# Will this change to a Trainium2 kernel pass its check?

The kernel runs 3 model parts in a row (gptneo, difft, gpt2xl) on the 8 cores of one Trainium2 chip. It is written with Tile and Bass and kept as a source tree under src/, which a build step joins into one file. The check builds it, runs it in the instruction-level simulator with the race detector on, and compares the outputs with a reference. The source before the change passes.

## The change

~~~diff
--- a/src/common/consts.py
+++ b/src/common/consts.py
@@ -12,7 +12,8 @@
     nc.gpsimd.affine_select(out=far[:], in_=far[:], pattern=[[1, 128]], compare_op=ALU.is_ge, fill=NEG, base=-1, channel_multiplier=-1)
     ones = pool.new("c.ones", [128, 128], F32)
     nc.vector.memset(ones[:], 1.0)
+    nc.vector.memset(pool.new("c.eps", [128, 1], F32)[:], ctx.eps)
     ones16 = pool.new("c.ones16", [128, 128], BF16)
     nc.vector.memset(ones16[:], 1.0)
-BUFFERS = {"c.ident": 256, "c.causal": 256, "c.far": 256, "c.ones": 512, "c.ones16": 256}
+BUFFERS = {"c.ident": 256, "c.causal": 256, "c.far": 256, "c.ones": 512, "c.eps": 4, "c.ones16": 256}
 
--- a/src/common/ctx.py
+++ b/src/common/ctx.py
@@ -7,7 +7,7 @@
     def __init__(self, tc, ins, outs):
         self.tc, self.nc, self.ins, self.outs = tc, tc.nc, ins, outs
         self.pid = tc.nc.partition_id()
-        self.turn = 0
+        self.turn, self.act_set, self.eps = 0, None, 1e-5
         self.ex = {}
     def open(self, stack, buffers, order, plans):
         tc, self.plans = self.tc, plans
--- a/src/common/norm.py
+++ b/src/common/norm.py
@@ -16,10 +16,8 @@
     full, rest = divmod(count, 128)
     k1 = full + bool(rest) if k1 is None else k1
     return [(128, slice(k0, min(k1, full)))] + ([(rest, slice(full, full + 1))] if rest and k1 > full else [])
-def rsqrt_of(ctx, sums, count, eps, n):
-    v = ctx.small.tile([128, n], F32, name="var", tag="var", bufs=2)
-    ctx.nc.vector.tensor_scalar(out=v[:], in0=sums, scalar1=1.0 / count, scalar2=eps, op0=ALU.mult, op1=ALU.add)
-    return rsqrt(ctx, v[:])
+def rsqrt_of(ctx, sums, count, eps):
+    return rsqrt(ctx, sums, eps, 1.0 / count)
 def mean_of(ctx, x16, count, n, plus=None):
     mean = ctx.small.tile([128, n], F32, name="mean", tag="mean", bufs=2)
     sums = column_sums(ctx, x16, count, n)
@@ -39,7 +37,7 @@
     for p, ks in parts(count):
         nc.scalar.activation(out=sq[0:p, ks, :], in_=c[0:p, ks, :], func=ACTF.Square)
     yield True
-    r = rsqrt_of(ctx, column_sums(ctx, sq, count, n), count, eps, n)
+    r = rsqrt_of(ctx, column_sums(ctx, sq, count, n), count, eps)
     scaled = ctx.sums.tile([128, k, n], F32, name="scaled", tag="scaled")
     for piece in range(out.pieces):
         k0, k1 = out.span(piece)
--- a/src/common/rsqrt.py
+++ b/src/common/rsqrt.py
@@ -1,17 +1,15 @@
-from concourse import mybir
-from src.common.types import ALU, F32
-MAGIC = 0x5F1FFFF9
-STEPS = ((0.703952253, 0.703952253 * 2.38924456), (0.5, 1.5))
-def rsqrt(ctx, v, name="rsqrt"):
-    nc, (p, n) = ctx.nc, v.shape
+from src.common.types import ACTF, F32
+LN_EXP = "natural_log_exp_and_others"
+def use_ln_exp(ctx):
+    if ctx.act_set != LN_EXP:
+        ctx.nc.scalar.preload_act_table_set(LN_EXP)
+        ctx.act_set = LN_EXP
+def rsqrt(ctx, v, eps, scale=1.0, name="rsqrt"):
+    p, n = v.shape
+    use_ln_exp(ctx)
     y = ctx.small.tile([128, n], F32, name=name, tag=name, bufs=2)[0:p, :]
-    t = ctx.small.tile([128, n], F32, name=name + "_t", tag=name + "_t", bufs=2)[0:p, :]
-    bits = t.bitcast(mybir.dt.int32)
-    nc.vector.tensor_scalar(out=bits, in0=v.bitcast(mybir.dt.int32), scalar1=1, scalar2=None, op0=ALU.logical_shift_right)
-    nc.vector.tensor_scalar(out=y.bitcast(mybir.dt.int32), in0=bits, scalar1=-1, scalar2=MAGIC, op0=ALU.mult, op1=ALU.add)
-    for slope, top in STEPS:
-        nc.vector.tensor_tensor(out=t, in0=y, in1=y, op=ALU.mult)
-        nc.vector.scalar_tensor_tensor(out=t, in0=t, scalar=-slope, in1=v, op0=ALU.mult, op1=ALU.mult)
-        nc.vector.scalar_tensor_tensor(out=y, in0=t, scalar=top, in1=y, op0=ALU.add, op1=ALU.mult)
+    ctx.nc.scalar.activation(out=y, in_=v, func=ACTF.Ln, bias=ctx.arena["c.eps"][0:p, :], scale=scale)
+    assert eps == ctx.eps
+    ctx.nc.scalar.activation(out=y, in_=y, func=ACTF.Exp, scale=-0.5)
     return y
 
--- a/src/common/softmax.py
+++ b/src/common/softmax.py
@@ -1,8 +1,10 @@
+from src.common.rsqrt import use_ln_exp
 from src.common.types import ACTF, ALU, AXIS, BF16
 def exp_rows(ctx, scores, name="exps", width=512):
     nc, (rows, n) = ctx.nc, scores.shape
     top, total = ctx.tiny("row_max"), ctx.tiny("row_sum")
     nc.vector.tensor_reduce(out=top[0:rows, :], in_=scores, axis=AXIS.X, op=ALU.max, negate=True)
+    use_ln_exp(ctx)
     e = ctx.work.tile([128, width], BF16, name=name, tag=name, bufs=4)
     nc.scalar.activation(out=e[0:rows, 0:n], in_=scores, func=ACTF.Exp, bias=top[0:rows, :], scale=1.0, accum_out=total[0:rows, :])
     inv = ctx.tiny("row_inv")
--- a/src/common/stream.py
+++ b/src/common/stream.py
@@ -6,15 +6,15 @@
         self.behind = None
     def gate(self, arrival):
         self.behind = arrival
-    def load(self, tile, pieces):
+    def load(self, tile, pieces, queues=None):
         tc, sem = self.ctx.tc, self.sems[self.next % RING]
         self.next += 1
         with tc.tile_critical(name=f"load_{self.next}", done={(sem, 16 * len(pieces)): [tile[:]]}):
             if self.behind:
                 self.ctx.nc.sync.wait_ge(*self.behind)
                 self.behind = None
-            for out, in_ in pieces:
-                self.ctx.nc.sync.dma_start(out=out, in_=in_).then_inc(sem, 16)
+            for n, (out, in_) in enumerate(pieces):
+                (queues[n % len(queues)] if queues else self.ctx.nc.sync).dma_start(out=out, in_=in_).then_inc(sem, 16)
 class Panels:
     def __init__(self, ctx, name, rows, cols, per, dtype, part=128):
         self.per, self.rows, self.part, self.cols = per, rows, part, cols
--- a/src/common/vectors.py
+++ b/src/common/vectors.py
@@ -5,7 +5,8 @@
         rows = sum(-(-v.shape[0] // 128) for _, v in vectors)
         assert rows <= 128
         stage = self.stage = ctx.arena.new(f"{name}.rows", [128, 128], BF16)
-        nc.gpsimd.memset(stage[:], 0.0)
+        if any(v.shape[0] % 128 for _, v in vectors):
+            nc.gpsimd.memset(stage[:], 0.0)
         row = 0
         for key, v in vectors:
             full, rest = divmod(v.shape[0], 128)
--- a/src/difft/attn.py
+++ b/src/difft/attn.py
@@ -31,7 +31,7 @@
             nc.tensor.matmul(m, lhsT=turned[u][:, j, :], rhs=v[:, j, :], start=j == 0, stop=j == keys - 1)
         sq, total = ctx.work.tile([128, VE], BF16, name="mix_sq", tag="mix_sq", bufs=1), ctx.tiny("mix_ss")
         nc.scalar.activation(out=sq[:], in_=m, func=ACTF.Square, accum_out=total[:])
-        r = rsqrt_of(ctx, total[:], VE, EPS, 1)
+        r = rsqrt_of(ctx, total[:], VE, EPS)
         nc.vector.tensor_scalar_mul(out=r, in0=r, scalar1=OUT_SCALE)
         mixed[u] = ctx.work.tile([128, 2, E], BF16, name="mixn", tag="mixn")
         nc.vector.scalar_tensor_tensor(out=mixed[u][:].rearrange("p h e -> p (h e)"), in0=m, scalar=r, in1=a["d.gh"][:], op0=ALU.mult, op1=ALU.mult)
--- a/src/difft/ffn.py
+++ b/src/difft/ffn.py
@@ -10,6 +10,7 @@
         f, is_up = m
         if not is_up:
             gates[f] = ctx.work.tile([128, 384], F32, name="silu", tag="silu")
+            ctx.act_set = None
             ctx.nc.scalar.activation(out=gates[f][:, 0:n], in_=bank, func=ACTF.Silu)
         else:
             ctx.nc.vector.tensor_tensor(out=hid[:, f, :], in0=bank, in1=gates[f][:, 0:n], op=ALU.mult)
--- a/src/difft/load.py
+++ b/src/difft/load.py
@@ -1,3 +1,4 @@
+from src.common.rsqrt import use_ln_exp
 from src.common.stream import Panels
 from src.common.types import ACTF, ALU, AXIS, BF16, F32
 from src.common.vectors import Columns
@@ -32,6 +33,7 @@
     pairs = lam[:].rearrange("p (m two) e -> p m two e", two=2)
     nc.vector.tensor_tensor(out=prod[:], in0=pairs[:, :, 0, :], in1=pairs[:, :, 1, :], op=ALU.mult)
     nc.vector.tensor_reduce(out=dots[:], in_=prod[:], axis=AXIS.X, op=ALU.add)
+    use_ln_exp(ctx)
     nc.scalar.activation(out=dots[:], in_=dots[:], func=ACTF.Exp)
     cut = arena.new("d.cut", [128, 1], F32)
     nc.vector.tensor_tensor(out=cut[:], in0=dots[:, 0:1], in1=dots[:, 1:2], op=ALU.subtract)
--- a/src/gpt2xl/config.py
+++ b/src/gpt2xl/config.py
@@ -14,8 +14,8 @@
     "x.cols": (91 * 4, "g.qa", "end"),
     "x.cols.rows": (256, "load", "g.qa"),
     "x.mask": (4, "load", "x.a"),
-    "x.raw": (RAW * STAGE * 512, "g.ob", "g.fa"),
-    "x.kT": (2 * B * PITCH * 2, "g.fa", "x.a"),
+    "x.raw": (RAW * STAGE * 512, "load", "g.ob"),
+    "x.kT": (2 * B * PITCH * 2, "g.qb", "x.a"),
     "x.v": (B * 256 * 2, "d.fa", "x.a"),
     "x.qz": (6 * ZPITCH * 2, "d.fa", "x.a"),
     "x.x3": (SLOTS * 2, "d.qb", "x.a"),
--- a/src/gpt2xl/ffn.py
+++ b/src/gpt2xl/ffn.py
@@ -9,6 +9,7 @@
     hid, w, outs = a.new("x.hid", [128, KF, B], BF16), ctx.xw["up"], blocks(HID)
     def done(f, bank):
         n = bank.shape[0]
+        ctx.act_set = None
         ctx.nc.scalar.activation(out=hid[0:n, f, :], in_=bank, func=ACTF.Gelu_apprx_tanh, bias=ctx.x("b_up", f)[0:n, :], scale=1.0)
     width = dict(outs)
     yield from weights_still(ctx, outs, range(KD), lambda k, f: w(k)[:, f * 128 : f * 128 + width[f]], sequences(ctx.ex["x.h1"]), B, done)
--- a/src/gpt2xl/load.py
+++ b/src/gpt2xl/load.py
@@ -47,7 +47,7 @@
                 _past(ctx, raw, "gpt2xl_k_past", b + RAW * STAGE)
             yield True
 def values(ctx):
-    ctx.nc.gpsimd.memset(ctx.arena.new("x.qz", [128, 2, 3, ZPITCH], BF16)[:], 0.0)
+    ctx.nc.vector.memset(ctx.arena.new("x.qz", [128, 2, 3, ZPITCH], BF16)[:], 0.0)
     ctx.xv = []
     for b in range(0, B, STAGE):
         ctx.xv.append(ctx.arena.piece("x.v", b * 512, [128, STAGE, 4, 64], BF16))
--- a/src/gpt2xl/oproj.py
+++ b/src/gpt2xl/oproj.py
@@ -7,7 +7,7 @@
     nc, count = ctx.nc, 0
     sums = ctx.ex[name]
     send = sums.parts[0]
-    nc.gpsimd.memset(send[:], 0.0)
+    nc.vector.memset(send[:], 0.0)
     for part in (range(0, 10), range(10, KD)):
         bank = ctx.mm()
         view = bank[:, 0 : len(part) * B].rearrange("p (d b) -> p d b", b=B)
--- a/src/gptneo/ffn.py
+++ b/src/gptneo/ffn.py
@@ -6,6 +6,7 @@
     n = tokens(c)
     hid = ctx.arena.new(f"g.hid.{c}", [128, KF, n], BF16)
     def done(f, bank):
+        ctx.act_set = None
         ctx.nc.scalar.activation(out=hid[:, f, :], in_=bank, func=ACTF.Gelu_apprx_tanh, bias=ctx.g("b_up", f), scale=1.0)
     yield from weights_still(ctx, [(f, 128) for f in range(KF)], range(KD), lambda k, f: ctx.gw["up"](k)[:, f * 128 : (f + 1) * 128], ctx.ex[f"g.h1.{c}"], n, done, lead=3, pieces=2)
 def down(ctx, c):
--- a/src/gptneo/load.py
+++ b/src/gptneo/load.py
@@ -7,7 +7,7 @@
 def rows(ctx):
     own = ctx.arena.new("g.own", [80, D], BF16)
     x = ctx.ins["gptneo_x"].rearrange("(g r i) d -> g r i d", g=5, r=8)
-    ctx.stream.load(own, [(own[g * 16 : g * 16 + 16, :], x[g, ctx.mine(1, 1), :, :].rearrange("r i d -> (r i) d")) for g in range(5)])
+    ctx.stream.load(own, [(own[g * 16 : g * 16 + 16, :], x[g, ctx.mine(1, 1), :, :].rearrange("r i d -> (r i) d")) for g in range(5)], (ctx.nc.sync, ctx.nc.scalar))
 def _panels(ctx, name, rows, cols, per, src):
     w = ctx.gw[name] = Panels(ctx, f"g.w{name}", rows, cols, per, BF16)
     w.load(ctx.stream, [(slice(0, cols), ctx.ins[src])])
@@ -16,8 +16,8 @@
     for n in ("k", "q", "v"):
         _panels(ctx, n, D, HEADS * E, 8, f"gptneo_w_{n}")
 def weights2(ctx):
-    ctx.stream.gate(ctx.ex["g.h0.b"].exchange.arrived[1])
     _panels(ctx, "o", HEADS * E, D, 2, "gptneo_w_o")
+def weights3(ctx):
     _panels(ctx, "up", D, HID, 4, "gptneo_w_up")
     _panels(ctx, "dn", HID, D, 2, "gptneo_w_down")
 def columns(ctx):
--- a/src/gptneo/qkv.py
+++ b/src/gptneo/qkv.py
@@ -8,13 +8,13 @@
 def layer_norm(ctx):
     nc, a = ctx.nc, ctx.arena
     x, xn = a["g.own"], a.new("g.xn", [80, D], BF16)
-    stats, mv, var = (t[0:80, :] for t in (ctx.tiny("bn", 24), ctx.tiny("mv", 2), ctx.tiny("ln_var")))
+    stats, mv = (t[0:80, :] for t in (ctx.tiny("bn", 24), ctx.tiny("mv", 2)))
     for j in range(4):
         nc.vector.bn_stats(out=stats[:, 6 * j : 6 * j + 6], in_=x[:, 512 * j : 512 * j + 512])
     nc.vector.bn_aggr(out=mv, in_=stats.rearrange("p (j s) -> p j s", j=4))
-    nc.vector.tensor_scalar_add(out=var, in0=mv[:, 1:2], scalar1=EPS)
-    nc.vector.tensor_scalar(out=xn[:], in0=x[:], scalar1=mv[:, 0:1], scalar2=rsqrt(ctx, var), op0=ALU.subtract, op1=ALU.mult)
+    nc.vector.tensor_scalar(out=xn[:], in0=x[:], scalar1=mv[:, 0:1], scalar2=rsqrt(ctx, mv[:, 1:2], EPS), op0=ALU.subtract, op1=ALU.mult)
     banks = [turn(ctx, [xn[:, (k + j) * 128 : (k + j + 1) * 128] for j in range(8)], 80, 128) for k in range(0, KD, 8)]
+    ctx.g1.turn()
     for c in CHUNKS:
         n, s0 = slots(c), CHUNKS[c][0] * OWN
         for piece, bank in enumerate(banks):
--- a/src/schedule.py
+++ b/src/schedule.py
@@ -9,13 +9,14 @@
     g_load.rows(c)
     consts.make(c)
     g_load.columns(c)
+    g_qkv.layer_norm(c)
+    g_load.weights1(c)
     g_load.more_columns(c)
     d_load.small(c)
-    c.g1.turn()
-    g_qkv.layer_norm(c)
-    g_load.weights1(c)
     x_load.small(c)
+    c.stream.gate(c.ex["g.h0.b"].exchange.arrived[1])
     g_load.weights2(c)
+    x_load.first_keys(c)
 def prepare(c):
     c.g.turn()
     yield True
@@ -27,19 +28,19 @@
 def g_qa(c):
     weave(g_qkv.qkv(c, "a"), (prepare(c), 4, 1))
 def g_qb(c):
-    weave(g_qkv.qkv(c, "b"), (chain(g_attn.attention(c, "a"), g_oproj.project(c, "a")), 1, 1))
+    weave(g_qkv.qkv(c, "b"), (chain(g_attn.attention(c, "a"), g_oproj.project(c, "a")), 1, 0.8), (x_load.keys(c), 2, 1.3))
+    g_load.weights3(c)
 def g_ob(c):
-    x_load.first_keys(c)
-    weave(g_attn.attention(c, "b"), (g_oproj.middle(c, "a"), 3, 1.5))
+    weave(g_attn.attention(c, "b"), (g_oproj.middle(c, "a"), 1, 1.5))
     run(g_oproj.project(c, "b"))
 def g_fa(c):
-    weave(chain(g_ffn.up(c, "a"), g_ffn.down(c, "a")), (x_load.keys(c), 1, 2.4), (g_oproj.middle(c, "b"), 7, 2.5), (g_finish.sums(c, "a"), 25, 4))
+    weave(chain(g_ffn.up(c, "a"), g_ffn.down(c, "a")), (g_oproj.middle(c, "b"), 7, 2.5), (g_finish.sums(c, "a"), 25, 4))
 def g_ub(c):
     d_load.weights1(c)
     weave(g_ffn.up(c, "b"), (g_finish.finish(c, "a"), 5, 1), (d_qkv.qkv(c, "a"), 11, 1.5))
 def g_db(c):
     d_load.weights2(c)
-    weave(g_ffn.down(c, "b"), (chain(d_attn.attention(c, "a"), d_oproj.project(c, "a")), 1, 1.2), (g_finish.sums(c, "b"), 9, 4), (d_oproj.middle(c, "a"), 15, 1))
+    weave(g_ffn.down(c, "b"), (chain(d_attn.attention(c, "a"), d_oproj.project(c, "a")), 1, 1.2), (d_oproj.middle(c, "a"), 14, 1), (g_finish.sums(c, "b"), 9, 4))
 def d_fa(c):
     x_load.values(c)
     weave(chain(d_ffn.up(c, "a"), d_ffn.down(c, "a")), (g_finish.finish(c, "b"), 1, 3))
~~~

## Review

The diff makes the memset of stage in src/common/vectors.py conditional and moves ctx.g1.turn() from src/schedule.py into src/gptneo/qkv.py, behind the banks list. Which lines of src/ define or call turn, and which define the Columns objects?

~~~text
$ grep -rnE 'turn\(|Columns\(|def turn|psum|space=|\.g1\b' src
src/gptneo/attn.py:23:    def turn_probs(u):
src/gptneo/attn.py:26:        evac(ctx, pT[:, 0:keys, :], turn(ctx, [probs[u][:, j * 128 : (j + 1) * 128] for j in range(keys)], 128, 128))
src/gptneo/load.py:24:    ctx.g1 = Columns(ctx, "g.cols1", [(n, ctx.ins[f"gptneo_{n}"]) for n in ("g_a", "b_a")], ctx.nc.scalar)
src/gptneo/load.py:26:    ctx.g = Columns(ctx, "g.cols", [(n, ctx.ins[f"gptneo_{n}"]) for n in ("b_o", "g_m", "b_m", "b_down", "b_up")], ctx.nc.scalar)
src/gptneo/load.py:31:        bank = turn(ctx, [own[:, (k + j) * 128 : (k + j + 1) * 128] for j in range(8)], 80, 128)
src/gptneo/qkv.py:17:    banks = [turn(ctx, [xn[:, (k + j) * 128 : (k + j + 1) * 128] for j in range(8)], 80, 128) for k in range(0, KD, 8)]
src/gptneo/qkv.py:22:            nc.vector.tensor_tensor(out=part[:], in0=bank[:, :, s0 : s0 + n], in1=spread(ctx.g1("g_a")[:, k : k + 8], n), op=ALU.mult)
src/gptneo/qkv.py:23:            nc.vector.tensor_tensor(out=ctx.ex[f"g.h0.{c}"].own(piece)[:], in0=part[:], in1=spread(ctx.g1("b_a")[:, k : k + 8], n), op=ALU.add)
src/gptneo/qkv.py:42:            rows = turn(ctx, [vT[:, j * 128 : (j + 1) * 128] for j in range(g)], 128, 128)
src/schedule.py:14:    c.g1.turn()
src/schedule.py:20:    c.g.turn()
src/schedule.py:26:    c.x.turn()
src/schedule.py:59:    turns = [o.turn(c.arena[y], o.width) for o, y in zip(c.out, ("g.y.a", "g.y.b", "d.y.a"))]
src/schedule.py:70:    run(y1.turn(c.arena["d.y.b"], y1.width))
src/schedule.py:73:    run(y2.turn(c.arena["x.y"], y2.width))
src/common/transpose.py:1:def turn(ctx, blocks, rows, cols):
src/common/ctx.py:19:        self.psum = {
src/common/ctx.py:20:            "mm": stack.enter_context(tc.psum_pool(name="ps_mm", bufs=3)),
src/common/ctx.py:21:            "tp": stack.enter_context(tc.psum_pool(name="ps_tp", bufs=2)),
src/common/ctx.py:22:            "at": stack.enter_context(tc.psum_pool(name="ps_at", bufs=2)),
src/common/ctx.py:23:            "st": stack.enter_context(tc.psum_pool(name="ps_st", bufs=1)),
src/common/ctx.py:26:        return self.psum[kind].tile([128, 512], F32, name=f"bank_{kind}", tag=kind)
src/common/ctx.py:28:        return self.psum["tp"].tile([128, 1024], BF16, name="bank_tp", tag="tp")
src/common/output.py:10:    def turn(self, y, count):
src/common/output.py:13:            bank = turn(self.ctx, [y[:, k, :] for k in blocks], 128, self.n)
src/common/output.py:18:            evac(self.ctx, self.rows[:, count - rest : count], turn(self.ctx, [y[0:rest, count // 128, :]], rest, self.n)[:, 0, :])
src/common/vectors.py:19:    def turn(self):
src/difft/attn.py:24:    def turn_probs(u):
src/difft/attn.py:27:        evac(ctx, turned[u][:, 0:keys, :], turn(ctx, [probs[u][:, j * 128 : (j + 1) * 128] for j in range(keys)], 128, 128))
src/difft/attn.py:38:    def turn_mix(u):
src/difft/attn.py:39:        evac(ctx, mixT[:, :, u[0] * 128 : (u[0] + 1) * 128], turn(ctx, [mixed[u][:, h, :] for h in range(2)], 128, E))
src/difft/load.py:20:    ctx.d = Columns(ctx, "d.cols", [(n, ins[f"difft_{n}"]) for n in ("g_a", "g_m")], nc.scalar)
src/difft/load.py:30:    ctx.d.turn()
src/difft/qkv.py:39:            view = turn(ctx, [turned[:, h, :] for h in range(4)], 128, E)
src/gpt2xl/attn.py:26:        evac(ctx, pT[:], turn(ctx, [e[:, 0:PAST]], 2 * B, 128)[:, 0, :])
src/gpt2xl/load.py:26:    ctx.x = Columns(ctx, "x.cols", own + [(n, ins[f"gpt2xl_{n}"]) for n in ("g_a", "b_a", "b_o", "g_m", "b_m", "b_down", "b_up")], ctx.nc.sync)
src/gpt2xl/load.py:44:            bank = turn(ctx, [raw[:, j, 2 * pair : 2 * pair + 2, :].rearrange("p h e -> p (h e)") for j in range(STAGE)], 128, 128)
~~~

The grep showed turn in src/common/transpose.py:1, Columns.turn in src/common/vectors.py:19, and a pool tp with bufs=2 at src/common/ctx.py:21. Which bank does Columns.turn take, and how many rows of stage does it read, including any that the conditional memset leaves unwritten?

~~~text
$ cat -n src/common/vectors.py | sed -n '1,40p'
1	from src.common.types import BF16, F32
2	class Columns:
3	    def __init__(self, ctx, name, vectors, queue):
4	        nc, self.at, self.ctx, self.name = ctx.nc, {}, ctx, name
5	        rows = sum(-(-v.shape[0] // 128) for _, v in vectors)
6	        assert rows <= 128
7	        stage = self.stage = ctx.arena.new(f"{name}.rows", [128, 128], BF16)
8	        nc.gpsimd.memset(stage[:], 0.0)
9	        row = 0
10	        for key, v in vectors:
11	            full, rest = divmod(v.shape[0], 128)
12	            if full:
13	                queue.dma_start(out=stage[row : row + full, :], in_=v[0 : full * 128].rearrange("(r c) -> r c", c=128))
14	            if rest:
15	                queue.dma_start(out=stage[row + full : row + full + 1, 0:rest], in_=v[full * 128 : full * 128 + rest].rearrange("(r c) -> r c", r=1))
16	            self.at[key] = (row, full + bool(rest))
17	            row += full + bool(rest)
18	        self.rows = rows
19	    def turn(self):
20	        ctx, rows = self.ctx, self.rows
21	        bank = ctx.tp()
22	        ctx.nc.tensor.transpose(bank[:, 0:rows], self.stage[0:rows, :], ctx.arena["c.ident"][0:rows, 0:rows])
23	        self.tile = ctx.arena.new(self.name, [128, rows], F32)
24	        ctx.nc.vector.tensor_copy(out=self.tile[:], in_=bank[:, 0:rows])
25	    def __call__(self, key, k=None):
26	        row, n = self.at[key]
27	        return self.tile[:, row : row + n] if k is None else self.tile[:, row + k : row + k + 1]
~~~

Columns.turn takes one ctx.tp() bank and transposes stage[0:rows], which full vectors cover, so the dropped memset leaves no read row unwritten. The moved g1.turn is the open risk. How does layer_norm use its two banks after the place where the diff inserts ctx.g1.turn()?

~~~text
$ cat -n src/gptneo/qkv.py | sed -n '1,50p'
1	from src.common.evac import evac
2	from src.common.matmul import weights_still
3	from src.common.norm import spread
4	from src.common.rsqrt import rsqrt
5	from src.common.transpose import turn
6	from src.common.types import ALU, BF16, F32
7	from src.gptneo.config import CHUNKS, D, E, EPS, HEADS, KD, OWN, SCALE, T, slots, tokens
8	def layer_norm(ctx):
9	    nc, a = ctx.nc, ctx.arena
10	    x, xn = a["g.own"], a.new("g.xn", [80, D], BF16)
11	    stats, mv, var = (t[0:80, :] for t in (ctx.tiny("bn", 24), ctx.tiny("mv", 2), ctx.tiny("ln_var")))
12	    for j in range(4):
13	        nc.vector.bn_stats(out=stats[:, 6 * j : 6 * j + 6], in_=x[:, 512 * j : 512 * j + 512])
14	    nc.vector.bn_aggr(out=mv, in_=stats.rearrange("p (j s) -> p j s", j=4))
15	    nc.vector.tensor_scalar_add(out=var, in0=mv[:, 1:2], scalar1=EPS)
16	    nc.vector.tensor_scalar(out=xn[:], in0=x[:], scalar1=mv[:, 0:1], scalar2=rsqrt(ctx, var), op0=ALU.subtract, op1=ALU.mult)
17	    banks = [turn(ctx, [xn[:, (k + j) * 128 : (k + j + 1) * 128] for j in range(8)], 80, 128) for k in range(0, KD, 8)]
18	    for c in CHUNKS:
19	        n, s0 = slots(c), CHUNKS[c][0] * OWN
20	        for piece, bank in enumerate(banks):
21	            k, part = 8 * piece, ctx.sums.tile([128, 8, n], F32, name="ln_part", tag="centred")
22	            nc.vector.tensor_tensor(out=part[:], in0=bank[:, :, s0 : s0 + n], in1=spread(ctx.g1("g_a")[:, k : k + 8], n), op=ALU.mult)
23	            nc.vector.tensor_tensor(out=ctx.ex[f"g.h0.{c}"].own(piece)[:], in0=part[:], in1=spread(ctx.g1("b_a")[:, k : k + 8], n), op=ALU.add)
24	            ctx.ex[f"g.h0.{c}"].send(piece)
25	def qkv(ctx, c):
26	    a, n, g = ctx.arena, tokens(c), len(CHUNKS[c])
27	    t0 = CHUNKS[c][0] * 128
28	    if c == "a":
29	        a.new("g.kT", [128, HEADS, T], BF16)
30	        a.new("g.v", [128, 5, HEADS * E], BF16)
31	    qT = a.new(f"g.qT.{c}", [128, HEADS, n], BF16)
32	    def done(m, bank):
33	        what, h = m
34	        view = bank.rearrange("p (r g i) -> p r g i", r=8, g=g)
35	        if what == "v":
36	            vT = ctx.work.tile([128, n], BF16, name="vT", tag="vT")
37	            out = vT[:]
38	        else:
39	            out = a["g.kT"][:, h, t0 : t0 + n] if what == "k" else qT[:, h, :]
40	        evac(ctx, out.rearrange("p (g r i) -> p r g i", r=8, g=g), view, scale=SCALE if what == "q" else None)
41	        if what == "v":
42	            rows = turn(ctx, [vT[:, j * 128 : (j + 1) * 128] for j in range(g)], 128, 128)
43	            evac(ctx, a["g.v"][:, CHUNKS[c][0] : CHUNKS[c][0] + g, h * E : (h + 1) * E], rows)
44	    outs = [((what, h), 128) for what, h in (("k", 0), ("q", 0), ("k", 1), ("q", 1), ("v", 0), ("v", 1))]
45	    yield from weights_still(ctx, outs, range(KD), lambda k, m: ctx.gw[m[0]](k)[:, m[1] * E : (m[1] + 1) * E], ctx.ex[f"g.h0.{c}"], n, done, lead=2, pieces=2)
~~~

The two tp banks of layer_norm are the ones that src/gptneo/qkv.py:17 collects; ctx.tp and its pool lie near src/common/ctx.py:19-28. What size and count of slots does tp have?

~~~text
$ cat -n src/common/ctx.py | sed -n '1,60p'
1	import concourse.bass as bass
2	from src.common.arena import Arena
3	from src.common.exchange import Mesh
4	from src.common.stream import Stream
5	from src.common.types import BF16, F32
6	class Ctx:
7	    def __init__(self, tc, ins, outs):
8	        self.tc, self.nc, self.ins, self.outs = tc, tc.nc, ins, outs
9	        self.pid = tc.nc.partition_id()
10	        self.turn = 0
11	        self.ex = {}
12	    def open(self, stack, buffers, order, plans):
13	        tc, self.plans = self.tc, plans
14	        self.small = stack.enter_context(tc.sbuf_pool(name="small", bufs=4))
15	        self.work = stack.enter_context(tc.sbuf_pool(name="work", bufs=2))
16	        self.sums = stack.enter_context(tc.sbuf_pool(name="sums", bufs=1))
17	        self.arena = Arena(stack.enter_context(tc.sbuf_pool(name="arena", bufs=1)), buffers, order)
18	        self.stream, self.mesh = Stream(self), Mesh(self)
19	        self.psum = {
20	            "mm": stack.enter_context(tc.psum_pool(name="ps_mm", bufs=3)),
21	            "tp": stack.enter_context(tc.psum_pool(name="ps_tp", bufs=2)),
22	            "at": stack.enter_context(tc.psum_pool(name="ps_at", bufs=2)),
23	            "st": stack.enter_context(tc.psum_pool(name="ps_st", bufs=1)),
24	        }
25	    def mm(self, kind="mm"):
26	        return self.psum[kind].tile([128, 512], F32, name=f"bank_{kind}", tag=kind)
27	    def tp(self):
28	        return self.psum["tp"].tile([128, 1024], BF16, name="bank_tp", tag="tp")
29	    def tiny(self, name, cols=1):
30	        return self.small.tile([128, cols], F32, name=name, tag=name)
31	    def mine(self, step, count):
32	        return bass.ds(self.pid * step, count)
~~~

qkv.py:20-23 read every bank of the list in both chunks after line 17, and ctx.py:21 gives tp two slots. Where does turn in src/common/transpose.py, found in the first grep, take its banks: from the same tp slots?

~~~text
$ cat -n src/common/transpose.py | sed -n '1,12p'
1	def turn(ctx, blocks, rows, cols):
2	    assert len(blocks) * rows <= 1024
3	    view = ctx.tp()[0:cols, 0 : len(blocks) * rows].rearrange("p (b r) -> p b r", r=rows)
4	    for b, block in enumerate(blocks):
5	        ctx.nc.tensor.transpose(view[:, b, :], block, ctx.arena["c.ident"][0:rows, 0:rows])
6	    return view
~~~

The open point is a third tile of tag tp, asked for while two earlier ones at ctx.py:21 still have reads to come at qkv.py:22. Where in lib/concourse is a slot of a pool released, and what happens when no slot is free?

~~~text
$ grep -rnE 'deadlock|Deadlock|released|use after|slot_release|release_slot|def tile\(' lib/concourse
(library or docs, not printed)
~~~

Other hazards the diff opens include the earlier lifetimes of x.raw and x.kT, the moved gate, and weights3. Which lines of src/ place these regions, and which lines set or name the arrived semaphores and the phases of the order?

~~~text
$ grep -rnE '"(load|end|[gdx]\.(qa|qb|ob|fa|ub|db|qa))"|arrived|first_keys|ORDER|x\.raw|x\.kT' src
src/main.py:12:    last = schedule.ORDER[-1]
src/main.py:13:    buffers = {**gptneo.BUFFERS, **difft.BUFFERS, **gpt2xl.BUFFERS, **{n: (size, "load", last) for n, size in consts.BUFFERS.items()}}
src/main.py:15:        ctx.open(stack, buffers, schedule.ORDER, {**gptneo.EXCHANGES, **difft.EXCHANGES, **gpt2xl.EXCHANGES})
src/gptneo/config.py:10:_AT = {"a": dict(sum="g.fa", o1="g.ob", dn1="g.ub", qkv="g.qa", att="g.qb", o="g.qb", mid="g.ob", up="g.fa", dn="g.fa", fin="g.ub", out="d.ub", out1="d.db"),
src/gptneo/config.py:11:       "b": dict(sum="g.db", o1="g.fa", dn1="d.fa", qkv="g.qb", att="g.ob", o="g.ob", mid="g.fa", up="g.ub", dn="g.db", fin="d.fa", out="d.ub", out1="d.db")}
src/gptneo/config.py:15:    "g.wq": (KD * HEADS * E * 2, "load", "g.qb"),
src/gptneo/config.py:16:    "g.wk": (KD * HEADS * E * 2, "load", "g.qb"),
src/gptneo/config.py:17:    "g.wv": (KD * HEADS * E * 2, "load", "g.qb"),
src/gptneo/config.py:18:    "g.wo": (HEADS * D * 2, "load", "g.ob"),
src/gptneo/config.py:19:    "g.wup": (KD * HID * 2, "load", "g.ub"),
src/gptneo/config.py:20:    "g.wdn": (KF * D * 2, "load", "g.db"),
src/gptneo/config.py:21:    "g.cols1": (32 * 4, "load", "load"),
src/gptneo/config.py:22:    "g.cols1.rows": (256, "load", "load"),
src/gptneo/config.py:23:    "g.cols.rows": (256, "load", "g.qa"),
src/gptneo/config.py:24:    "g.cols": (72 * 4, "g.qa", "d.fa"),
src/gptneo/config.py:25:    "g.kT": (HEADS * T * 2, "g.qa", "g.ob"),
src/gptneo/config.py:26:    "g.v": (5 * HEADS * E * 2, "g.qa", "g.ob"),
src/gptneo/config.py:27:    "g.xT": (KD * 80 * 4, "g.qa", "g.fa"),
src/gptneo/config.py:28:    "g.xmean": (80 * 4, "g.qa", "g.fa"),
src/gptneo/config.py:29:    "g.own": (D * 2, "load", "g.qa"),
src/gptneo/config.py:30:    "g.xn": (D * 2, "load", "g.qa"),
src/gptneo/config.py:31:    **_per_chunk("h0s", lambda c: KD * slots(c) * 2, "load", "g.qb"),
src/gptneo/config.py:32:    **_per_chunk("h0", lambda c: KD * tokens(c) * 2, "load", "qkv"),
src/gptneo/load.py:19:    ctx.stream.gate(ctx.ex["g.h0.b"].exchange.arrived[1])
src/schedule.py:32:    x_load.first_keys(c)
src/schedule.py:55:    c.stream.gate(c.ex["d.h1.b"].exchange.arrived[1])
src/schedule.py:79:    ("load", ("g.h0.a", "g.h0.b"), lambda c: start(c)),
src/schedule.py:80:    ("g.qa", (), lambda c: g_qa(c)),
src/schedule.py:81:    ("g.qb", ("g.o.a",), lambda c: g_qb(c)),
src/schedule.py:82:    ("g.ob", ("g.h1.a", "g.o.b"), lambda c: g_ob(c)),
src/schedule.py:83:    ("g.fa", ("g.h1.b", "g.d.a"), lambda c: g_fa(c)),
src/schedule.py:84:    ("g.ub", ("d.h0.a",), lambda c: g_ub(c)),
src/schedule.py:85:    ("g.db", ("g.d.b", "d.o.a", "d.h1.a"), lambda c: g_db(c)),
src/schedule.py:86:    ("d.fa", ("d.h0.b", "d.d.a"), lambda c: d_fa(c)),
src/schedule.py:87:    ("d.qb", ("x.h0",), lambda c: d_qb(c)),
src/schedule.py:90:    ("d.ub", ("x.h1", "d.d.b"), lambda c: d_ub(c)),
src/schedule.py:91:    ("d.db", ("x.d",), lambda c: d_db(c)),
src/schedule.py:93:    ("end", (), lambda c: end(c)),
src/schedule.py:95:ORDER = [name for name, _, _ in PHASES]
src/common/rank0.py:14:    arrived = mesh.ctx.tc.alloc_semaphore(f"rank0_{name}", fresh=True)
(94 lines in all)
~~~

transpose.py:3 draws from the same two tp slots. The library grep pointed to tile_rust.pyi lines 75 and 101 and tile_scheduler.py lines 119 to 146, without the release rule; the placement grep listed phases. What do the docs say of a tile request beyond bufs while an older tile is still read?

~~~text
$ grep -rnE '[Dd]eadlock|bufs.*(slot|wait|rotat|release)|(last|later) (use|read|access).*(releas|slot)|releas.*(last|slot|tile)' docs
(library or docs, not printed)
~~~

The docs grep pointed to 02-tile.md lines 206 and 246: a release depends on every accessor of its tile, and a written order that needs a later free on one engine stops. Does that order rule hold always, or may the scheduler place g1's bank ahead of the banks of qkv.py:17?

~~~text
$ cat -n docs/trainium-docs/programming-models/02-tile.md | sed -n '192,262p'
(library or docs, not printed)
~~~

The rule for written order at 02-tile.md:206 matters if src/ fixes its order. Which lines of src/ set a schedule mode, a priority or a critical section?

~~~text
$ grep -rnE 'manual_schedule|priority|TileContext|tile_critical|auto_bufs|schedul' src
src/main.py:2:from src import schedule
src/main.py:12:    last = schedule.ORDER[-1]
src/main.py:15:        ctx.open(stack, buffers, schedule.ORDER, {**gptneo.EXCHANGES, **difft.EXCHANGES, **gpt2xl.EXCHANGES})
src/main.py:16:        schedule.trace(ctx)
src/schedule.py:97:    with ctx.tc.manual_schedule():
src/common/stream.py:12:        with tc.tile_critical(name=f"load_{self.next}", done={(sem, 16 * len(pieces)): [tile[:]]}):
src/common/exchange.py:53:        with self.ctx.tc.tile_critical(name=name, done={(step, 1): tensors}):
src/common/exchange.py:58:        with self.ctx.tc.tile_critical(name=f"wait_{name}", done={(step, 1): [tensor]}):
~~~

02-tile.md:202-208 keep order per engine inside a manual region, and src/schedule.py:97 opens one without an engines argument. Does that region enclose the load phase of line 79, which calls start, and in which order do its phases run?

~~~text
$ cat -n src/schedule.py | sed -n '74,112p'
74	    last = output.send(c, "third", [y2])
75	    output.store(c, "second", [y1], sent, [token_tiles(c, 1, d_config.CHUNKS["b"], d_config.OWN)])
76	    rows = c.outs[2].rearrange("(r j) d -> r j d", j=x_config.OWN)
77	    output.store(c, "third", [y2], last, [[(slice(0, x_config.OWN), x_config.OWNERS, rows)]])
78	PHASES = [
79	    ("load", ("g.h0.a", "g.h0.b"), lambda c: start(c)),
80	    ("g.qa", (), lambda c: g_qa(c)),
81	    ("g.qb", ("g.o.a",), lambda c: g_qb(c)),
82	    ("g.ob", ("g.h1.a", "g.o.b"), lambda c: g_ob(c)),
83	    ("g.fa", ("g.h1.b", "g.d.a"), lambda c: g_fa(c)),
84	    ("g.ub", ("d.h0.a",), lambda c: g_ub(c)),
85	    ("g.db", ("g.d.b", "d.o.a", "d.h1.a"), lambda c: g_db(c)),
86	    ("d.fa", ("d.h0.b", "d.d.a"), lambda c: d_fa(c)),
87	    ("d.qb", ("x.h0",), lambda c: d_qb(c)),
88	    ("d.ab", ("d.o.b",), lambda c: d_ab(c)),
89	    ("x.a", ("d.h1.b", "x.o"), lambda c: x_a(c)),
90	    ("d.ub", ("x.h1", "d.d.b"), lambda c: d_ub(c)),
91	    ("d.db", ("x.d",), lambda c: d_db(c)),
92	    ("x.f", (), lambda c: x_f(c)),
93	    ("end", (), lambda c: end(c)),
94	]
95	ORDER = [name for name, _, _ in PHASES]
96	def trace(ctx):
97	    with ctx.tc.manual_schedule():
98	        for _, exchanges, phase in PHASES:
99	            for name in exchanges:
100	                open_exchange(ctx, name)
101	            phase(ctx)
102	            ctx.mesh.next_phase()
103	        ctx.mesh.close()
~~~

Line 97 encloses each phase of line 99 to 101, load with start first, so PE order is fixed and the bank cycle stands. Open still: x.raw and x.kT now live earlier, from src/gpt2xl/config.py. How does the Arena of src/common/ctx.py:2 place regions, and when would it refuse before scheduling?

~~~text
$ cat -n src/common/arena.py | sed -n '1,60p'
1	import random
2	from src.common.types import size_of
3	LINE = 64
4	def _place(names, spans):
5	    placed, offsets = [], {}
6	    for name in names:
7	        size, lo, hi = spans[name]
8	        spot = 0
9	        for start, end in sorted((o, o + n) for o, n, a, b in placed if a <= hi and lo <= b):
10	            if spot + size <= start:
11	                break
12	            spot = max(spot, end)
13	        placed.append((spot, size, lo, hi))
14	        offsets[name] = spot
15	    return offsets, max(o + n for o, n, _, _ in placed)
16	def pack(buffers, order, tries=60):
17	    at, spans = {s: n for n, s in enumerate(order)}, {}
18	    for name, (size, first, last) in buffers.items():
19	        spans[name] = (-(-size // LINE) * LINE, at[first], at[last])
20	        assert at[first] <= at[last], name
21	    need = max(sum(n for n, lo, hi in spans.values() if lo <= s <= hi) for s in range(len(order)))
22	    draw, names = random.Random(1), sorted(spans, key=lambda b: (-spans[b][0], b))
23	    best = _place(names, spans)
24	    for _ in range(tries):
25	        if best[1] > need:
26	            noise = {b: spans[b][0] * (spans[b][2] - spans[b][1] + 1) ** draw.uniform(0, 1) * draw.uniform(0.5, 1.5) for b in names}
27	            best = min(best, _place(sorted(names, key=lambda b: -noise[b]), spans), key=lambda r: r[1])
28	    return best
29	class Arena:
30	    def __init__(self, pool, buffers, order):
31	        self.pool, self.buffers, self.tiles = pool, buffers, {}
32	        self.offsets, self.used = pack(buffers, order)
33	    def new(self, name, shape, dtype):
34	        free = size_of(dtype)
35	        for n in shape[1:]:
36	            free *= n
37	        assert free <= self.buffers[name][0], (name, free, self.buffers[name])
38	        assert name not in self.tiles, name
39	        self.tiles[name] = self.pool.tile(list(shape), dtype, name=name.replace(".", "_"), offset=self.offsets[name])
40	        return self.tiles[name]
41	    def piece(self, name, at, shape, dtype):
42	        free = size_of(dtype)
43	        for n in shape[1:]:
44	            free *= n
45	        assert at + free <= self.buffers[name][0], (name, at, free)
46	        key = f"{name}.{at}"
47	        self.tiles[key] = self.pool.tile(list(shape), dtype, name=key.replace(".", "_"), offset=self.offsets[name] + at)
48	        return self.tiles[key]
49	    def __getitem__(self, name):
50	        return self.tiles[name]
~~~

arena.py:39 places tiles at packed offsets and holds no limit on the packed total; the total for the new x.raw and x.kT spans was not computed, so out of memory stays open. The bank cycle is decided by qkv.py:17-23, vectors.py:19-24 and ctx.py:21. Does the check on the changed kernel stop with that cycle?

## Verdict

1. The change moves ctx.g1.turn() from schedule.py:14, ahead of layer_norm, to behind the banks list of qkv.py:17. Before, the g1 bank was copied before layer_norm asked for its two banks.
2. Slots: ctx.py:21 gives tp two slots. KD is 16 (g.cols1 holds 32 columns for two vectors, config.py:21 and load.py:24), so qkv.py:17 takes two banks by transpose.py:3, and vectors.py:21 now asks for a third.
3. Readers: qkv.py:22 reads both banks in both chunks after that request. The docs say that a release depends on every accessor, so neither slot is free before those vector reads.
4. The cycle: the third bank waits for a read at qkv.py:22; that read needs ctx.g1("g_a"), the tile that vectors.py:24 fills from the third bank. The copy also stands ahead of the read on the vector engine, whose order schedule.py:97 fixes, as it does PE order. Nothing breaks the cycle, so the build likely reports a deadlock.
5. The conditional memset is closed: vectors.py:22 reads stage[0:rows], and full vectors write all those rows at line 13.
6. Open: whether the longer x.raw and x.kT spans still fit (arena.py:6-28 was read, the total was not computed), the moved gate with weights3, the semaphore counts of the two-queue load, and the activation tables. These weigh less than the cycle.

Forecast: deadlock.

## The check

~~~text
tile_stack_gptneo_difft_gpt2xl.py: 39 modules, 1386 lines
E   concourse.bass_interp.DeadlockException: Deadlock detected!
E   Tile bank_tp_207 (needed by I-208, InstMatmult from src/common/vectors.py:23) is waiting for a slot of tag 'tp' of pool 'ps_tp' (bufs=2); all of that tag's slots are held by bank_tp_189, bank_tp_198.
E   If the tiles on a line above must be live at the same time, raise bufs= for their tag or give some of them another tag.
Core 0 deadlocked waiting for tile slot bank_tp_207 (space=PSUM, bytes=262144, tag=Some("tp_ps_tp_117")) in I-208
(cores stuck: [0]; every core's waits and its program are in check.log)
1 failed
~~~

## Finding the cause

The check answered that a deadlock does stop the build: bank_tp_207, needed at vectors.py:23, waits while bank_tp_189 and bank_tp_198 hold both tp slots. In which exact lines of the changed layer_norm in src/gptneo/qkv.py do the two banks and ctx.g1.turn() stand?

~~~text
$ cat -n src/gptneo/qkv.py | sed -n '8,25p'
8	def layer_norm(ctx):
9	    nc, a = ctx.nc, ctx.arena
10	    x, xn = a["g.own"], a.new("g.xn", [80, D], BF16)
11	    stats, mv = (t[0:80, :] for t in (ctx.tiny("bn", 24), ctx.tiny("mv", 2)))
12	    for j in range(4):
13	        nc.vector.bn_stats(out=stats[:, 6 * j : 6 * j + 6], in_=x[:, 512 * j : 512 * j + 512])
14	    nc.vector.bn_aggr(out=mv, in_=stats.rearrange("p (j s) -> p j s", j=4))
15	    nc.vector.tensor_scalar(out=xn[:], in0=x[:], scalar1=mv[:, 0:1], scalar2=rsqrt(ctx, mv[:, 1:2], EPS), op0=ALU.subtract, op1=ALU.mult)
16	    banks = [turn(ctx, [xn[:, (k + j) * 128 : (k + j + 1) * 128] for j in range(8)], 80, 128) for k in range(0, KD, 8)]
17	    ctx.g1.turn()
18	    for c in CHUNKS:
19	        n, s0 = slots(c), CHUNKS[c][0] * OWN
20	        for piece, bank in enumerate(banks):
21	            k, part = 8 * piece, ctx.sums.tile([128, 8, n], F32, name="ln_part", tag="centred")
22	            nc.vector.tensor_tensor(out=part[:], in0=bank[:, :, s0 : s0 + n], in1=spread(ctx.g1("g_a")[:, k : k + 8], n), op=ALU.mult)
23	            nc.vector.tensor_tensor(out=ctx.ex[f"g.h0.{c}"].own(piece)[:], in0=part[:], in1=spread(ctx.g1("b_a")[:, k : k + 8], n), op=ALU.add)
24	            ctx.ex[f"g.h0.{c}"].send(piece)
25	def qkv(ctx, c):
~~~

Those lines show the order: qkv.py:16 takes two banks, line 17 asks for a third by ctx.g1.turn(), and lines 20 to 23 read the first two later. Does the check pass when the g1 bank is requested and copied before the two banks of xn are taken?

The message names bank_tp_207, needed by the transpose at src/common/vectors.py:23, which waits for a slot of tag tp, while bank_tp_189 and bank_tp_198 hold both slots of that tag. Those two are the banks that src/gptneo/qkv.py:16 collects. They stay live until the last tensor_tensor of line 22, which also reads ctx.g1("g_a"). That tile is filled by the copy in Columns.turn from bank_tp_207, so the copy waits for the slot, the slot for the reads of line 22, and those reads for the copy. The moved call ctx.g1.turn() at line 17 set this off: it asks for a third bank with both earlier ones still to be read, inside the fixed order of manual_schedule.

~~~diff
--- a/src/gptneo/qkv.py
+++ b/src/gptneo/qkv.py
@@ -13,8 +13,8 @@
         nc.vector.bn_stats(out=stats[:, 6 * j : 6 * j + 6], in_=x[:, 512 * j : 512 * j + 512])
     nc.vector.bn_aggr(out=mv, in_=stats.rearrange("p (j s) -> p j s", j=4))
     nc.vector.tensor_scalar(out=xn[:], in0=x[:], scalar1=mv[:, 0:1], scalar2=rsqrt(ctx, mv[:, 1:2], EPS), op0=ALU.subtract, op1=ALU.mult)
+    ctx.g1.turn()
     banks = [turn(ctx, [xn[:, (k + j) * 128 : (k + j + 1) * 128] for j in range(8)], 80, 128) for k in range(0, KD, 8)]
-    ctx.g1.turn()
     for c in CHUNKS:
         n, s0 = slots(c), CHUNKS[c][0] * OWN
         for piece, bank in enumerate(banks):
~~~

The build likely gets past this cycle: the g1 bank is copied and freed on the vector engine before the second bank of xn needs its slot. The run then likely passes, though the packed arena, the moved gate and the two-queue load were not worked through.

~~~text
tile_stack_gptneo_difft_gpt2xl.py: 39 modules, 1386 lines
Relative error of output 0 in the simulator: 4.757e-03
Relative error of output 1 in the simulator: 6.747e-03
Relative error of output 2 in the simulator: 8.115e-03
1 passed
~~~

The fix was run again with one part left out at a time (lines of the changed kernel):
- src/gptneo/qkv.py:16: needed; without it: E   AttributeError: 'common_vectors__Columns' object has no attribute 'tile'
- src/gptneo/qkv.py:17: needed; without it: E   AssertionError: g.cols1

## Why

In the changed src/gptneo/qkv.py, layer_norm collected two banks of tag tp at line 16, and ctx.g1.turn() at line 17 asked for a third, while src/common/ctx.py gives that tag two slots. Line 22 still had to read both collected banks, together with ctx.g1("g_a"), which Columns.turn fills by a copy from the third bank. So the slot, the reads and the copy waited on each other. The build stopped with bank_tp_207 waiting while bank_tp_189 and bank_tp_198 held the slots. With those two lines swapped and the rest of the change kept, the check passed. Both runs kept manual_schedule() of src/schedule.py, so its share is not isolated.

In these runs, a third tp request placed between two collected banks and the reads of those banks that needed its copied result failed, whereas the order with g1 turned before the two banks were collected held.

Read before the verdict: src/common/vectors.py:1-40, src/gptneo/qkv.py:1-50, src/common/ctx.py:1-60, src/common/transpose.py:1-12, docs/trainium-docs/programming-models/02-tile.md:192-262, src/schedule.py:74-112, src/common/arena.py:1-60.
